# Will this change to a Trainium2 kernel pass its check?

The kernel runs 3 model parts in a row (t5enc, olmod, granited) on the 8 cores of one Trainium2 chip. It is written with Tile and Bass and kept as a source tree under src/, which a build step joins into one file. The check builds it, runs it in the instruction-level simulator with the race detector on, and compares the outputs with a reference. The source before the change passes.

## The change

~~~diff
--- a/src/schedule.py
+++ b/src/schedule.py
@@ -22,9 +22,9 @@
     F01 X2 F02 F03 X3 F04 O4 O5 X4 X5
 """
 FEED_FORWARD = """
-    sent load_down olmod.allocate olmod.load_qkv olmod.load_keys:12 olmod.rows
-    L1 G:0,2 C:2,3 G:2,4 C:4,5 G:4,5 olmod.load_values:1 L2 L3 G:5,7 J0 D0 part:0,0 sent L4 L5 G:7,9 first_rows sent
-    part:0,1 J1 olmod.masks G:9,11 olmod.keys:0 J2 G:11,13 olmod.load_values:5 olmod.keys:1 J3 I0 olmod.x
+    sent olmod.allocate olmod.load_qkv olmod.load_keys:12 olmod.rows
+    L1 G:0,2 C:2,3 G:2,4 C:4,5 G:4,5 olmod.load_values:1 J0 D0 part:0,0 sent L2 L3 G:5,8 first_rows sent
+    part:0,1 L4 L5 J1 olmod.masks G:8,11 olmod.keys:0 J2 G:11,13 olmod.load_values:5 olmod.keys:1 J3 I0 olmod.x
     olmod.turn_x olmod.keys:2 olmod.rotation olmod.queries olmod.keys:3 olmod.squares sent olmod.gain olmod.keys:4
     J4 olmod.keys:5 olmod.new_values olmod.load_values:10 olmod.no_tokens olmod.place_values J5 olmod.keys:6
     olmod.rotate olmod.tables olmod.keys:7,8 olmod.norm_qk olmod.keys:9 olmod.place_qk olmod.keys:10,11
--- a/src/t5enc/loads.py
+++ b/src/t5enc/loads.py
@@ -27,13 +27,10 @@
         L.w_o, ins["w_o"][:, :].rearrange("(r p j) n -> p r j n", p=P, j=2),
         L.w_o[:].rearrange("p (r j) n -> p r j n", j=2),
     )
-    s.run("t5_ffn", [
-        w_o,
-        *(hidden(L, n, m, name) for n in range(len(SLICES)) for m, name in enumerate(("w_gate", "w_up"))),
-    ])
-def down(L):
-    w = by_tile(L.ins["w_down"])
-    L.stream.run("t5_down", [Load(L.w_d, w[:, j, :], L.w_d[:, j, :], hold=1, lanes=5, piece=2048) for j in range(NF)])
+    w_d = by_tile(ins["w_down"])
+    down = [Load(L.w_d, w_d[:, j, :], L.w_d[:, j, :], piece=1024) for j in range(NF)]
+    first, second, last = ([hidden(L, n, m, name) for m, name in enumerate(("w_gate", "w_up"))] for n in range(3))
+    s.run("t5_ffn", [w_o, *first, *second, *down, *last])
 def hidden(L, n, m, name):
     lo, hi = SLICES[n]
     return Load(L.w_gu[n], by_tile(L.ins[name])[:, :, span(lo, hi - lo)], L.w_gu[n][:, m])
--- a/src/t5enc/steps.py
+++ b/src/t5enc/steps.py
@@ -98,7 +98,6 @@
     return {
         "F": lambda ij: up(*divmod(ij, 10)),
         "C": columns,
-        "load_down": lambda: loads.down(L),
         "sent": lambda: L.stream.payload_sent(),
         "L": lambda i: stats.ffn_row(L, i),
         "G": lambda n, m: ffn.ffn_unit(L, ORDER[n:m]),
~~~

## Review

The change moves the w_down loads from their own load_down step into the t5_ffn run, between the second and third hidden slices, and reorders FEED_FORWARD. What do the load functions and the stream calls in src/t5enc/loads.py look like before the change?

~~~text
$ cat -n src/t5enc/loads.py | sed -n '1,60p'
1	from concourse import bass
2	from src.common.base import P
3	from src.common.layout import by_block, by_tile, span
4	from src.common.stream import Load
5	from src.t5enc.config import DC, HALF, HEADS, NB, NF, NT, SLICES, STRIP
6	def x_tile(L, i):
7	    return Load(L.x[i], L.ins["x"][i * P : (i + 1) * P, :])
8	def w_halves(L, name, which):
9	    src = by_block(L.ins[name][:, :], HALF)
10	    w = L.w_qkv[which]
11	    return [Load(w, src[h], w[:, span(h, 1, HALF), :]) for h in range(2)]
12	def first(L):
13	    s, (low, high) = L.stream, w_halves(L, "w_k", 1)
14	    gains = L.ins["g_a"][:].rearrange("(h p j) -> p h j", p=P, j=HALF)
15	    s.vectors("t5_gain", [(L.g_a, L.g_a[:].rearrange("p (h j) -> p h j", j=HALF), gains)])
16	    s.run("t5_x01", [x_tile(L, 0), x_tile(L, 1)])
17	    s.plain(low)
18	    s.run("t5_x2", [x_tile(L, 2)])
19	    s.plain(high)
20	def rest(L):
21	    s, ins = L.stream, L.ins
22	    s.run("t5_x35", [*(x_tile(L, i) for i in range(3, NT)), *w_halves(L, "w_q", 0), *w_halves(L, "w_v", 2)])
23	    strips = [Load(L.bias[h], bass.AP(ins["pos_bias"], h * NB, [[1, P], [1, STRIP]])) for h in range(HEADS)]
24	    with L.nc.allow_non_contiguous_dma(reason="256 gains, 2 per partition"):
25	        s.run("t5_bias", [*strips, Load(L.g_m, ins["g_m"][:].rearrange("(m p) -> p m", p=P))])
26	    w_o = Load(
27	        L.w_o, ins["w_o"][:, :].rearrange("(r p j) n -> p r j n", p=P, j=2),
28	        L.w_o[:].rearrange("p (r j) n -> p r j n", j=2),
29	    )
30	    s.run("t5_ffn", [
31	        w_o,
32	        *(hidden(L, n, m, name) for n in range(len(SLICES)) for m, name in enumerate(("w_gate", "w_up"))),
33	    ])
34	def down(L):
35	    w = by_tile(L.ins["w_down"])
36	    L.stream.run("t5_down", [Load(L.w_d, w[:, j, :], L.w_d[:, j, :], hold=1, lanes=5, piece=2048) for j in range(NF)])
37	def hidden(L, n, m, name):
38	    lo, hi = SLICES[n]
39	    return Load(L.w_gu[n], by_tile(L.ins[name])[:, :, span(lo, hi - lo)], L.w_gu[n][:, m])
40	def residual(L):
41	    x = L.ins["x"][:, :].rearrange("(i p) n -> p i n", p=P)
42	    L.stream.own(L.xs[:], x[:, :, bass.ds(L.kit.rank * DC, DC)])
~~~

The lines show load_down runs t5_down with hold=1, lanes=5, piece=2048 per w_down block, while the change folds these into t5_ffn with piece=1024 and neither hold nor lanes. What do Load's fields mean in src/common/stream.py, and how does run place pieces on lanes and send them?

~~~text
$ cat -n src/common/stream.py | sed -n '1,80p'
1	from contextlib import nullcontext
2	from typing import Any, NamedTuple
3	class Load(NamedTuple):
4	    tile: Any
5	    src: Any
6	    part: Any = None
7	    piece: int | None = None
8	    hold: int = 0
9	    lanes: int = 0
10	class Stream:
11	    LANES = 10
12	    def __init__(self, tc):
13	        self.tc, self.nc = tc, tc.nc
14	        self.ring = [tc.alloc_semaphore(f"lane{n}") for n in range(self.LANES)]
15	        self.lanes, self.lane = self.LANES, -1
16	        self.payloads = tc.alloc_semaphore("payloads")
17	        self.log = []
18	    def run(self, name, loads):
19	        count, done, moves = [0] * self.LANES, {}, []
20	        for load in loads:
21	            self.lanes = load.lanes or self.lanes
22	            lane = self.lane = (self.lane + 1) % self.lanes
23	            moves.append((load, self.ring[lane], count[lane]))
24	            count[lane] += 16
25	            done.setdefault((self.ring[lane], count[lane]), []).append(load.tile)
26	        with self.tc.tile_critical(name=name, done=done) as section:
27	            for load, sem, before in moves:
28	                self._start(load, sem, before)
29	        self.log.append(section.name)
30	    def _start(self, load, sem, before):
31	        sp = self.nc.sync
32	        if load.hold:
33	            sp.wait_ge(self.payloads, load.hold)
34	        if before:
35	            sp.wait_ge(sem, before)
36	        out = load.tile[:] if load.part is None else load.part
37	        kw = {} if load.piece is None else {"max_dma_last_dim": load.piece}
38	        sp.dma_start(out=out, in_=load.src, **kw).then_inc(sem, 16)
39	    def plain(self, *loads):
40	        for load in loads:
41	            kw = {} if load.piece is None else {"max_dma_last_dim": load.piece}
42	            self.log.append(self.nc.sync.dma_start(out=load.part, in_=load.src, **kw).ins.name)
43	    def payload_sent(self):
44	        self.nc.gpsimd.nop().then_inc(self.payloads, 1)
45	    def vectors(self, name, moves, scattered=None):
46	        nc, sem = self.nc, self.tc.alloc_semaphore(name)
47	        tiles = list({id(t): t for t, _, _ in moves}.values())
48	        short = nc.allow_non_contiguous_dma(reason=scattered) if scattered else nullcontext()
49	        with short, self.tc.tile_critical(name=name, done={(sem, 16 * len(moves)): tiles}) as section:
50	            for _, part, src in moves:
51	                nc.scalar.dma_start(out=part, in_=src).then_inc(sem, 16)
52	        self.log.append(section.name)
53	    def own(self, out, src):
54	        self.log.append(self.nc.gpsimd.dma_start(out=out, in_=src).ins.name)
~~~

Lane count and lane position persist between runs (lines 21-22), so dropping lanes=5 may change the lanes of later runs. How does src/schedule.py order the items, and when are banks placed for the t5 feed-forward rings?

~~~text
$ cat -n src/schedule.py | sed -n '1,80p'
1	from src.common.handover import keep_rows
2	from src.common.order import see_all
3	from src.common.script import Runner
4	from src.granited import steps as granited
5	from src.granited.config import B as GRANITED_ROWS
6	from src.olmod import steps as olmod
7	from src.olmod.config import B as OLMOD_ROWS
8	from src.t5enc import plan
9	from src.t5enc import steps as t5enc
10	START = """
11	    B6 T0 U0 B1 T1 U1 B1 K0 T2 R0 K1 E0 R1 U2 E1 T3 K2 R2 E2 U3 T4 K3 R3 U4 E3 T5 K4 R4 K5 E4 U5
12	    R5 E5 Q0 V0
13	"""
14	ATTENTION = """
15	    S0 Q2 S1 Q1 P0 V5 S2 V1 P1 V4 S3 V3 P2 S4 V2 P3 S5 A0 Q3 A1 N0 P4 M0 A2 P5 S6 Q4 S7 A3 N1
16	    Q5 P6 M1 S8 A4 Y0 P7 A5 S9 N2 O0 P8 A6 X0 S10 H1 A7 M2 N3 P9 S11 O1
17	"""
18	LAST_ATTENTION = """
19	    A8 M3 A9 N4 P10 Y3 P11 X1 M4 A10 A11 F00 N5 O2 O3 M5
20	"""
21	FIRST_HIDDEN = """
22	    F01 X2 F02 F03 X3 F04 O4 O5 X4 X5
23	"""
24	FEED_FORWARD = """
25	    sent load_down olmod.allocate olmod.load_qkv olmod.load_keys:12 olmod.rows
26	    L1 G:0,2 C:2,3 G:2,4 C:4,5 G:4,5 olmod.load_values:1 L2 L3 G:5,7 J0 D0 part:0,0 sent L4 L5 G:7,9 first_rows sent
27	    part:0,1 J1 olmod.masks G:9,11 olmod.keys:0 J2 G:11,13 olmod.load_values:5 olmod.keys:1 J3 I0 olmod.x
28	    olmod.turn_x olmod.keys:2 olmod.rotation olmod.queries olmod.keys:3 olmod.squares sent olmod.gain olmod.keys:4
29	    J4 olmod.keys:5 olmod.new_values olmod.load_values:10 olmod.no_tokens olmod.place_values J5 olmod.keys:6
30	    olmod.rotate olmod.tables olmod.keys:7,8 olmod.norm_qk olmod.keys:9 olmod.place_qk olmod.keys:10,11
31	    olmod.scores olmod.load_values:12 olmod.late
32	"""
33	OLMOD = """
34	    load_output load_gate_up:4 softmax t5enc.D:1,0,2 weights values:0,10 t5enc.Z0 t5enc.D:1,2,4 values:10,12
35	    load_gate_up:16 mix t5enc.part:1 t5enc.G:13,17 granited.allocate output t5enc.G:17,21 load_down:6 norm_y t5enc.G:21,22
36	    residual t5enc.G:22,25 residual_rows t5enc.Z1 hidden granited.load_early down t5enc.D2
37	    granited.load_gate_up:0,3 granited.vectors granited.constants granited.keys:0,0,1,2 settle sum t5enc.part:2
38	    granited.own_gains granited.open_x
39	"""
40	GRANITED = """
41	    load_gate_up:0,7 load:0 t5enc.D3 t5enc.part:3 keys:0,3 olmod.norm first_x rope
42	    olmod.result:0 project:0 olmod.result:1 x attend:0 t5enc.Z2 t5enc.D4 load_x out:0 t5enc.Z3 t5enc.D5 mlp:0
43	    load_gate_up:1,7 tables idle:10 down:0 load:1 next:1 keys:1,0,1,2,3 idle:4 project:1 heard t5enc.part:4 t5enc.part:5
44	    attend:1 idle:16 out:1 t5enc.Z4 idle:16
45	    mlp:1 t5enc.Z5 load_gate_up:2,7 tables idle:10 down:1 load:2 next:2 t5enc.rows keys:2,0,1,2,3 idle:4 project:2
46	    attend:2 t5enc.W0 t5enc.W1 t5enc.W2 t5enc.W3 t5enc.W4 t5enc.W5 idle:9 out:2 idle:9 mlp:2 idle:9 down:2
47	"""
48	def program(kit, t5, ol, gr):
49	    ex, arena = kit.ex, kit.arena
50	    run = Runner({
51	        "t5enc": t5enc.steps(t5),
52	        "olmod": olmod.steps(ol) | {"x": lambda: keep_rows(kit.nc, plan.out_rows(t5, OLMOD_ROWS), ol.xn[:])},
53	        "granited": granited.steps(gr) | {"x": lambda: granited.take_x(gr, ol.res[0:GRANITED_ROWS, :])},
54	    })
55	    t5enc.open_layer(t5)
56	    ol.ss_all, gr.before = plan.next_landing(t5, 2 * OLMOD_ROWS), ol
57	    olmod.open_layer(ol)
58	    run("t5enc", START)
59	    t5enc.late_constants(t5)
60	    with ex.block(plan.block(t5)):
61	        plan.attention_banks(t5)
62	        run("t5enc", ATTENTION)
63	        t5.ring = arena.banks("t5enc last attention")
64	        run("t5enc", LAST_ATTENTION)
65	        t5.ring = arena.banks("t5enc first hidden")
66	        run("t5enc", FIRST_HIDDEN)
67	        t5.ring, t5.down_ring, t5.sums_ring = (arena.banks(f"t5enc {n}") for n in ("ffn", "down", "sums"))
68	        run("t5enc", FEED_FORWARD)
69	    t5.ring, t5.down_ring = arena.banks("t5enc late"), arena.banks("t5enc last")
70	    with ex.block(olmod.block(ol, plan.late_landings(t5), 2)):
71	        run("olmod", OLMOD)
72	    with ex.block(granited.block(gr, plan.late_landings(t5), 4)):
73	        run("granited", GRANITED)
74	        see_all(kit.tc, kit.nc.sync, kit.stream.log, ex.log)
75	        run("granited", "finish")
~~~

The lines show the items from FEED_FORWARD run in text order, with rings ffn, down and sums placed just before; the change moves J0, D0 and part:0,0 ahead of L2, L3 and G:5,8. What do the items L, G, J, D, I, part, first_rows and C map to in src/t5enc/steps.py?

~~~text
$ cat -n src/t5enc/steps.py | sed -n '1,80p'
1	from src.common.base import ACTF
2	from src.common.constants import reversal
3	from src.common.layout import span
4	from src.common.matmul import idle
5	from src.common.section import Counters
6	from src.t5enc import attn, down, ffn, loads, plan, qkv, stats, wo
7	from src.t5enc.config import DH, KT_D, NF, ORDER
8	def open_layer(L):
9	    nc = L.nc
10	    plan.allocate(L)
11	    L.ffn_counters = Counters(L.tc, "ffn", "pe", "dve", "act", "mul")
12	    L.ring = L.arena.banks("t5enc start")
13	    loads.first(L)
14	    L.const.first()
15	    nc.scalar.activation(out=L.junk[:, 0:1], in_=L.const.zeros[:, 0:1], func=ACTF.Exp)
16	    idle(nc, L.ring.bank(), L.const.zeros, 8)
17	    nc.gpsimd.memset(L.mhalf[:], -0.5)
18	    L.kit.rank = nc.gpsimd.partition_id()
19	    for col in L.ssqcol:
20	        nc.vector.memset(col[:], 0.0)
21	    nc.vector.memset(L.v[:, :, :, DH : DH + 1], 1.0)
22	    nc.vector.tensor_copy(L.g_af[:], L.g_a[:])
23	    loads.rest(L)
24	def late_constants(L):
25	    for ssq in L.ssq:
26	        L.nc.gpsimd.memset(ssq[:], 0.0)
27	    reversal(L.nc, L.flip[:])
28	    L.const.rest()
29	    loads.residual(L)
30	def start_steps(L):
31	    evacs, first = [], []
32	    def project_k(i):
33	        if i == 0:
34	            first.extend(L.ring.bank() for _ in range(2))
35	            qkv.first_k(L, first, 0, KT_D // 2)
36	        elif i == 1:
37	            qkv.first_k(L, first, KT_D // 2, KT_D)
38	            evacs.extend(lambda n=n, bank=bank: qkv.scale_qk(L, 1, n, bank) for n, bank in enumerate(first))
39	        else:
40	            evacs.append(qkv.project_qk(L, 1, i))
41	    return {
42	        "B": lambda n: idle(L.nc, L.ring.bank(), L.const.zeros, n),
43	        "T": lambda i: qkv.transpose_x(L, i),
44	        "U": lambda i: qkv.row_stats(L, i),
45	        "R": lambda i: stats.row_broadcast(L, L.split[:, i, :], L.rb[:, span(i, 1)]),
46	        "K": project_k,
47	        "E": lambda i: evacs.pop(0)(),
48	        "Q": lambda i: qkv.project_qk(L, 0, i)(),
49	        "V": lambda b: qkv.project_v(L, b)(),
50	    }
51	def attention_steps(L):
52	    def unit(u):
53	        attn.scores(L, u)
54	        attn.softmax(L, u)
55	    def transposes(u):
56	        attn.transpose_p(L, u, 0)
57	        attn.transpose_p(L, u, 1)
58	    def arrive_mix(i, hold=False):
59	        L.ex.arrive(("mix", i), [plan.mix_view(L, i)], hold)
60	    def mix(i):
61	        attn.transpose_mix(L, i)
62	        L.ex.send(("mix", i), plan.mix_view(L, i), L.mixt[i % 2][:])
63	        if i != 1:
64	            arrive_mix(i)
65	    return {
66	        "S": unit,
67	        "P": transposes,
68	        "A": lambda u: attn.attend(L, u),
69	        "N": lambda i: attn.normalize(L, i),
70	        "M": mix,
71	        "H": lambda i: arrive_mix(i, hold=True),
72	        "Y": lambda i: wo.residual_t(L, i),
73	        "V": lambda b: qkv.project_v(L, b)(),
74	        "Q": lambda i: qkv.project_qk(L, 0, i)(),
75	        "O": lambda i: wo.project_o(L, i),
76	        "X": lambda i: wo.send_xy(L, i),
77	    }
78	def feed_forward_steps(L):
79	    later = [lambda: None]
80	    def up(i, j):
~~~

loads.rest runs inside open_layer (line 23), so w_down would now be issued at the kernel's start, long before the attention, while load_down ran in FEED_FORWARD. The map of G, J, D and part was cut at line 80. What do the remaining lines of src/t5enc/steps.py give for these items?

~~~text
$ cat -n src/t5enc/steps.py | sed -n '78,150p'
78	def feed_forward_steps(L):
79	    later = [lambda: None]
80	    def up(i, j):
81	        if j == 0:
82	            stats.ffn_columns(L, 0)
83	            stats.ffn_stats(L, 0)
84	        activate, gate = ffn.ffn_up(L, i, j)
85	        if j == 0:
86	            stats.ffn_row(L, 0)
87	        later.pop()()
88	        activate()
89	        later.append(gate)
90	        if j == 2:
91	            columns(1)
92	        if j == NF - 1:
93	            later.pop()()
94	    def columns(*tiles):
95	        for i in tiles:
96	            stats.ffn_columns(L, i)
97	        stats.ffn_stats(L, tiles[0], len(tiles))
98	    return {
99	        "F": lambda ij: up(*divmod(ij, 10)),
100	        "C": columns,
101	        "load_down": lambda: loads.down(L),
102	        "sent": lambda: L.stream.payload_sent(),
103	        "L": lambda i: stats.ffn_row(L, i),
104	        "G": lambda n, m: ffn.ffn_unit(L, ORDER[n:m]),
105	        "D": lambda i, *banks: down.down(L, i, *banks),
106	        "part": lambda i, *half: down.send(L, i, *half),
107	        "first_rows": lambda: down.first_rows(L),
108	        "J": lambda i: down.residual(L, i),
109	        "Z": lambda i, *part: down.total(L, i, *part),
110	        "I": lambda i: down.arrive_out(L),
111	        "rows": lambda: down.send_rows(L),
112	        "W": lambda i, *n: down.store_out(L, i, *n),
113	    }
114	def steps(L):
115	    return start_steps(L) | attention_steps(L) | feed_forward_steps(L)
~~~

G calls ffn.ffn_unit, J calls down.residual, D calls down.down, and part calls down.send; plan.allocate places the tiles in open_layer. Where does src/t5enc/plan.py place w_d and w_gu, and which other t5 tiles share the zone of w_d?

~~~text
$ cat -n src/t5enc/plan.py | sed -n '1,80p'
1	from src.common.arena import cut
2	from src.common.base import BF16, F32, KIB, N_CORES, P
3	from src.common.exchange import Block
4	from src.t5enc.config import (
5	    DC, DH, HEADS, KT_D, N_HID, N_PB, N_PT, N_SN, N_XY, NEXT, NF, NT, SLICES, SSQ_GROUPS, STRIP, T, D,
6	)
7	MIX_O = 0
8	PART_O = 0
9	SEND_O = 8 * KIB
10	XYRAW_O = 16 * KIB
11	SUM_O = 19 * KIB
12	ROWS_O = 20 * KIB
13	SST_O = ROWS_O + NT * DC * 2
14	LAND = 24 * KIB
15	SN_O = 0
16	PB_O = SN_O + N_SN * T * 4
17	PT_O = PB_O + N_PB * T * 2
18	JUNK_O = PT_O
19	SCRATCH = PT_O + N_PT * T * 2
20	def allocate(L):
21	    a = L.arena
22	    L.all_rows = L.nc.dram_tensor("t5_rows", [T, D], BF16)[:, :]
23	    e, f = a.zone("e"), a.zone("f")
24	    L.land, L.scratch = e("land", [LAND // 2]), f("scratch", [SCRATCH // 2])
25	    L.at_k = e.next
26	    w_k, w_q, w_v = (e(name, [KT_D, DC]) for name in ("w_k", "w_q", "w_v"))
27	    L.w_qkv = [w_q, w_k, w_v]
28	    L.xt, L.xyraw = cut(L.land, 0, [KT_D, T]), cut(L.land, XYRAW_O, [2, T])
29	    L.junk = cut(L.scratch, JUNK_O, [D])
30	    x, xy = a.zone("b"), a.zone("b")
31	    L.x = [x(f"x{i}", [D]) for i in range(NT)]
32	    L.xy = [xy(f"xy{i}", [16 * P]) for i in range(NT)]
33	    weights, down = a.zone("d"), a.zone("c")
34	    L.w_gu = [weights(f"w_gu{lo}", [2, KT_D, (hi - lo) * P]) for lo, hi in SLICES]
35	    L.w_d = down("w_d", [NF, D])
36	    attention(L, a.zone("a"))
37	    strips, ffn = a.zone("g"), a.zone("g")
38	    L.bias = [strips(f"bias{h}", [STRIP]) for h in range(HEADS)]
39	    feed_forward(L, ffn, a.zone("h"))
40	def attention(L, z):
41	    L.w_o = z("w_o", [KT_D, DC])
42	    L.qt, L.kt = z("qt", [2, T]), z("kt", [2, T])
43	    L.rb = z("rb", [T], F32)
44	    L.xs, L.xres = z("xs", [NT, DC]), z("xres", [2, T])
45	    L.mixq = [z(f"mixq{n}", [DC]) for n in range(2)]
46	    L.mixt = [z(f"mixt{n}", [2 * P]) for n in range(2)]
47	    L.xyp = [z(f"xyp{n}", [2 * P]) for n in range(N_XY)]
48	    L.sq = [z(f"sq{n}", [2 * P]) for n in range(N_XY)]
49	    L.ssqcol = [z(f"ssqcol{n}", [32]) for n in range(2)]
50	    L.ssqrow = [z(f"ssqrow{n}", [32 * len(group)]) for n, group in enumerate(SSQ_GROUPS)]
51	    L.v = z("v", [NT, HEADS, DH + 1])
52	    L.flip = z("flip", [P])
53	    L.g_a, L.g_af, L.g_m = z("g_a", [KT_D]), z("g_af", [KT_D], F32), z("g_m", [2])
54	    L.ssx, L.rstd, L.split = z("ssx", [NT], F32), z("rstd", [NT], F32), z("split", [NT, 2])
55	    L.nmax = z("nmax", [2 * 2 * NT], F32)
56	    L.rinv = z("rinv", [NT, HEADS], F32)
57	    z.next = z.hi - 32
58	    L.mhalf = z("mhalf", [1], F32)
59	def feed_forward(L, z, sums):
60	    L.hid = [z(f"hid{n}", [NF * P]) for n in range(N_HID)]
61	    L.gu = [z(f"gu{n}", [2 * P]) for n in range(3)]
62	    L.gl = [z(f"gl{n}", [P]) for n in range(3)]
63	    L.rb2 = [z(f"rb2_{n}", [P], F32) for n in range(N_HID)]
64	    L.sst = cut(L.land, SST_O, [2, 8, 32])
65	    L.sum, L.mine0 = cut(L.land, SUM_O, [DC], F32), cut(L.land, SST_O, [DC])
66	    L.ssq = [sums(f"ssq_in{n}", [8 * 32 * len(group)]) for n, group in enumerate(SSQ_GROUPS)]
67	    L.ssq2, L.rstd2, L.split2 = sums("ssq2", [NT, 8], F32), sums("rstd2", [NT], F32), sums("split2", [NT, 2])
68	def attention_banks(L):
69	    a = L.arena
70	    L.pt_bank, (L.o_bank,), L.s = a.fixed("t5enc exps"), a.fixed("t5enc products"), a.fixed("t5enc scores", 1024)
71	    L.ring = a.banks("t5enc attention")
72	def block(L):
73	    L.mix01 = L.arena.tile("mix01", [P, 2 * 8 * 2 * P], BF16, L.at_k)
74	    free = [L.land[:, LAND // 2 - 16 :], L.mix01[:]]
75	    return Block([*free, *(t[:] for t in (*L.xy, *L.ssq))], 2 * NT + len(SSQ_GROUPS) + 4)
76	def next_landing(L, n):
77	    return cut(L.ssq[0], 0, [n], F32)[0:N_CORES]
78	def late_landings(L):
79	    return [L.land[:, XYRAW_O // 2 : XYRAW_O // 2 + 16], L.all_rows]
80	def mix_view(L, i):
~~~

w_d lies in zone c, w_gu in zone d, and plan.allocate names no other t5 tile in zone c. Which values do src/t5enc/config.py lines give for SLICES, ORDER, N_HID and NF?

~~~text
$ cat -n src/t5enc/config.py | sed -n '1,60p'
1	from src.common.base import EVERY, N_CORES, P
2	T, D, FF = 768, 2048, 5120
3	NT = T // P
4	HEADS, DH = 4, 64
5	DC = D // N_CORES
6	FC = FF // N_CORES
7	KT_D = D // P
8	HALF = KT_D // 2
9	NF = FC // P
10	RMS_EPS = 1e-6
11	NB = 2 * T - 1
12	STRIP = T + (NT - 1) * P
13	N_SN, N_PB, N_PT = 2, 4, 8
14	N_XY = 3
15	N_HID = 5
16	NEXT = 48
17	DVE_ONLY = (1,)
18	SLICES = ((0, 2), (2, 4), (4, 5))
19	ORDER = [(1, j) for j in range(NF)] + [(i, j) for j in range(NF) for i in range(2, NT)]
20	SSQ_GROUPS = ((0,), (1,), (2, 3), (4, 5))
21	SPEC = {
22	    "w_q": (None, EVERY),
23	    "w_k": (None, EVERY),
24	    "w_v": (None, EVERY),
25	    "pos_bias": (EVERY, None),
26	    "w_o": (None, EVERY),
27	    "g_m": (EVERY,),
28	    "w_gate": (None, EVERY),
29	    "w_up": (None, EVERY),
30	    "w_down": (EVERY, None),
31	}
~~~

The tile list shows hid, gu, gl, rb2 as small rings in zone g and ssq tiles in zone h. ffn.ffn_unit and ffn_up write hid and read w_gu. Which engines and counters do src/t5enc/ffn.py lines use for them, and in what order?

~~~text
$ cat -n src/t5enc/ffn.py | sed -n '1,80p'
1	from src.common.base import ACTF, P
2	from src.common.evacuate import times
3	from src.common.matmul import accumulate
4	from src.t5enc.config import KT_D, N_HID, NF
5	from src.t5enc.plan import weights_of, xy_view
6	N_BANKS = 3
7	def gate_and_up(L, i, j, bank):
8	    xy = xy_view(L, i)
9	    for half in range(2):
10	        pairs = [(weights_of(L, half, k, j), xy[:, k // 2, k % 2 * P : (k % 2 + 1) * P]) for k in range(KT_D)]
11	        last = accumulate(L.nc, bank[:, half * P : (half + 1) * P], pairs)
12	    return last
13	def scale(L, gu, bank, rb2):
14	    return times(
15	        L.nc,
16	        gu[:].rearrange("p (h t) -> p h t", h=2),
17	        bank[:, 0 : 2 * P].rearrange("p (h t) -> p h t", h=2),
18	        rb2[:].unsqueeze(1).broadcast_to([P, 2, P]),
19	    )
20	def gelu(L, g, gu):
21	    return L.nc.scalar.activation(out=g[:], in_=gu[:, 0:P], func=ACTF.Gelu_apprx_tanh)
22	def multiply(L, i, j, g, gu):
23	    return times(L.nc, L.hid[i % N_HID][:, j * P : (j + 1) * P], g[:], gu[:, P : 2 * P])
24	def ffn_up(L, i, j):
25	    bank = L.ring.bank()
26	    gate_and_up(L, i, j, bank)
27	    n = NF * i + j
28	    gu, g = L.gu[n % 3], L.gl[n % 3]
29	    def activate():
30	        scale(L, gu, bank, L.rb2[i % N_HID])
31	        gelu(L, g, gu)
32	    return activate, lambda: multiply(L, i, j, g, gu)
33	def ffn_unit(L, todo):
34	    nc, n, c = L.nc, len(todo), L.ffn_counters
35	    banks = [L.ring.bank() for _ in range(min(n, N_BANKS, len(L.ring.places)))]
36	    tiles, slices = {i for i, j in todo}, {j // 2 for i, j in todo}
37	    done = dict(
38	        pe=[*(L.w_gu[n] for n in sorted(slices)), *(L.xy[i] for i in sorted(tiles))],
39	        dve=[*banks, *(L.rb2[i % N_HID] for i in sorted(tiles))],
40	        act=[],
41	        mul=[*L.gu[:n], *L.gl[:n], *(L.hid[i % N_HID] for i in sorted(tiles))],
42	    )
43	    with c.section(**{name: {n: whole} for name, whole in done.items()}):
44	        for k, (i, j) in enumerate(todo):
45	            if k >= len(banks):
46	                c.wait(nc.tensor, "dve", k - len(banks) + 1)
47	            c.step(gate_and_up(L, i, j, banks[k % len(banks)]), "pe")
48	        for k in range(n + 1):
49	            if k < n:
50	                gu = L.gu[k % 3]
51	                if k >= 3:
52	                    c.wait(nc.vector, "mul", k - 2)
53	                c.wait(nc.vector, "pe", k + 1)
54	                c.step(scale(L, gu, banks[k % len(banks)], L.rb2[todo[k][0] % N_HID]), "dve")
55	                c.wait(nc.scalar, "dve", k + 1)
56	                c.step(gelu(L, L.gl[k % 3], gu), "act")
57	            if k > 0:
58	                c.wait(nc.vector, "act", k)
59	                m = k - 1
60	                c.step(multiply(L, *todo[m], L.gl[m % 3], L.gu[m % 3]), "mul")
~~~

Item L calls stats.ffn_row and item C calls stats.ffn_columns and ffn_stats. Which tiles and banks do the lines of src/t5enc/stats.py read and write for rows 1 to 5?

~~~text
$ cat -n src/t5enc/stats.py | sed -n '1,80p'
1	from src.common.base import ALU, P
2	from src.common.matmul import column_to_rows
3	from src.common.norms import by_pow, two_summands
4	from src.t5enc.config import D, N_HID, RMS_EPS
5	from src.t5enc.plan import ssq_view
6	def rstd_of(L, ssq, rstd, split=None):
7	    by_pow(L.nc, rstd, ssq, RMS_EPS, D, L.mhalf[:, 0:1].broadcast_to([P, rstd.shape[1]]))
8	    if split is not None:
9	        two_summands(L.nc.gpsimd, split[:, :, 0], split[:, :, 1], rstd)
10	def row_broadcast(L, split, out_row):
11	    bank = L.ring.bank()
12	    column_to_rows(L.nc, bank[:, 0:P], [split[:, n : n + 1] for n in range(2)], L.const.ident[:])
13	    L.nc.vector.tensor_copy(out_row, bank[:, 0:P])
14	def ffn_columns(L, i):
15	    L.nc.vector.transpose(L.sst[:, i % 2], ssq_view(L, i))
16	def ffn_stats(L, i, tiles=1):
17	    lo, n = i % 2, 8
18	    part = L.sst[:, lo : lo + tiles, :, 0]
19	    while n > 1:
20	        n //= 2
21	        total = L.ssq2[:, i : i + tiles, n : 2 * n]
22	        L.nc.gpsimd.tensor_tensor(total, part[:, :, 0:n], part[:, :, n : 2 * n], ALU.add)
23	        part = total
24	    rstd_of(L, part[:, :, 0], L.rstd2[:, i : i + tiles], L.split2[:, i : i + tiles, :])
25	def ffn_row(L, i):
26	    row_broadcast(L, L.split2[:, i, :], L.rb2[i % N_HID][:])
~~~

By src/t5enc/config.py line 19 ORDER[7] is (4, 0), so the new G:5,8 reads rb2[4] (ffn.py line 54), while L4, which writes it (stats.py line 26), comes later. What do the Tile sources do with a read of a tile not yet written?

~~~text
$ grep -rnE '[Uu]ninit|[Uu]nwritten|not (yet )?written|never written|before (it is |any )?writ|without (a )?(prior )?writ|no writer|read.before' lib/concourse
(library or docs, not printed)
~~~

Which lines of src mention rb2, so that the complete list of its writers and readers is known?

~~~text
$ grep -rnE rb2 src
src/t5enc/stats.py:26:    row_broadcast(L, L.split2[:, i, :], L.rb2[i % N_HID][:])
src/t5enc/plan.py:63:    L.rb2 = [z(f"rb2_{n}", [P], F32) for n in range(N_HID)]
src/t5enc/ffn.py:13:def scale(L, gu, bank, rb2):
src/t5enc/ffn.py:18:        rb2[:].unsqueeze(1).broadcast_to([P, 2, P]),
src/t5enc/ffn.py:30:        scale(L, gu, bank, L.rb2[i % N_HID])
src/t5enc/ffn.py:39:        dve=[*banks, *(L.rb2[i % N_HID] for i in sorted(tiles))],
src/t5enc/ffn.py:54:                c.step(scale(L, gu, banks[k % len(banks)], L.rb2[todo[k][0] % N_HID]), "dve")
~~~

src/t5enc/stats.py line 26 is the list's writer of rb2 and ffn.py line 54 reads it; lib/concourse/bass_interp_rust.pyi line 462 points to a simulator check on unwritten or another tensor's bytes. What does the documentation around it say of when it raises and of the default?

~~~text
$ cat -n lib/concourse/bass_interp_rust.pyi | sed -n '440,490p'
(library or docs, not printed)
~~~

The stub at lib/concourse/bass_interp_rust.pyi says a simulated read of unwritten or another tensor's bytes raises by default; whether the build stops first stays open. G:5,8 reads rb2[4] before L4 writes it. Does the changed kernel stop at that read?

## Verdict

1. The change moves w_down into t5_ffn, issued from open_layer (steps.py line 23), drops load_down, makes G:5,7 G:5,8 and puts L4 and L5 after it.
2. Payload count: load_down held at 1 after the first sent; the new loads hold nothing. FEED_FORWARD still has four sent items, so the later counts keep their steps.
3. Memory of w_d: zone c (plan.py lines 33 and 35), in which plan.allocate names no other t5 tile.
4. Lanes: stream.py lines 19-25 count per run, and lines 34-35 wait for an earlier load of the run on the same lane. How the semaphores restart between runs was not read, so that stays open.
5. D0 and J0 earlier: the exchange order was not read and stays open.
6. Decisive: ORDER (config.py line 19) has five tile 1 entries, then (2,0), (3,0), (4,0). G:5,8 includes (4,0). ffn.py line 54 reads rb2[4 % 5]. The grep shows stats.py line 26 as its writer, through L4, which now follows. Before, L4 preceded G:7,9.
7. By default the simulator raises on a read of unwritten or foreign bytes. Whether the build stops first stays open. Bad read weighs most.

Forecast: bad read.

## The check

~~~text
tile_stack_t5enc_olmod_granited.py: 50 modules, 2306 lines
E   concourse.bass_interp.WorkerFailure: Worker process crashed during simulation: 1 (exit code 1), 2 (exit code 1), 3 (exit code 1), 5 (exit code 1), 6 (exit code 1), 7 (exit code 1), 8 (exit code 1)
E   Worker 1 raised RuntimeError: Attempt to read data for sbuf tensor rb2_4_180 (id: 84) accessed memory that's potentially conflicting with
E     - bias3_164 (debug: Some(OpDebugInfo(OpDebugInfoData { op_name: None, tensorizer_id: None, filename: Some("tile_stack_t5enc_olmod_granited.py"), lineno: Some(68), bass_funcname: Some("common_arena__Arena.tile"), kernel_name: Some("test_tile_stack_t5enc_olmod_granited:timed_kernel"), 
E    [len(self.mem_ids) = 335]
E   caused by RuntimeError: in instruction I-2448: OpDebugInfo(OpDebugInfoData { op_name: None, tensorizer_id: None, filename: Some("tile_stack_t5enc_olmod_granited.py"), lineno: Some(448), bass_funcname: Some("common_evacuate__times"), kernel_name: Some("test_tile_stack_t5enc_olmod_granited:timed_kernel"), 
E   (The other workers' errors are in this exception's `raised`, and on stderr.)
1 failed
~~~

## Finding the cause

The run raised in instruction I-2448 (times, the scale of ffn.py line 54): rb2_4 was read while its bytes were last written by bias3, as G:5,8 comes before L4. Which lines of src/schedule.py now hold L4 and G:5,8?

~~~text
$ grep -rnE 'L4|G:5,8|G:8,11' src/schedule.py
26:    L1 G:0,2 C:2,3 G:2,4 C:4,5 G:4,5 olmod.load_values:1 J0 D0 part:0,0 sent L2 L3 G:5,8 first_rows sent
27:    part:0,1 L4 L5 J1 olmod.masks G:8,11 olmod.keys:0 J2 G:11,13 olmod.load_values:5 olmod.keys:1 J3 I0 olmod.x
~~~

The grep showed src/schedule.py line 26 with L2 L3 G:5,8 and line 27 with L4 L5 after part:0,1, which is too late for tile 4. Does the check pass once L4 stands before G:5,8 and L5 stays before G:8,11?

The message names rb2_4, read in instruction I-2448 (times) on bytes last written by bias3; plan.py line 37 takes zone g for both the bias strips and the feed-forward tiles. ORDER (config.py line 19) puts (1, 0) to (1, 4) at 0 to 4, then (2, 0), (3, 0), (4, 0) at 5, 6, 7. The change widened G:5,7 to G:5,8, so the section includes (4, 0), and ffn.py line 54 reads rb2[4]. Its writer, stats.py line 26 through L4, stands on line 27 of src/schedule.py, after line 26 with G:5,8. The scale was therefore issued before the row broadcast. The widened G:5,8 with L4 moved behind it set the failure off. C:4,5, the statistics of tiles 4 and 5, already stands earlier on line 26.

~~~diff
--- a/src/schedule.py
+++ b/src/schedule.py
@@ -23,8 +23,8 @@
 """
 FEED_FORWARD = """
     sent olmod.allocate olmod.load_qkv olmod.load_keys:12 olmod.rows
-    L1 G:0,2 C:2,3 G:2,4 C:4,5 G:4,5 olmod.load_values:1 J0 D0 part:0,0 sent L2 L3 G:5,8 first_rows sent
-    part:0,1 L4 L5 J1 olmod.masks G:8,11 olmod.keys:0 J2 G:11,13 olmod.load_values:5 olmod.keys:1 J3 I0 olmod.x
+    L1 G:0,2 C:2,3 G:2,4 C:4,5 G:4,5 olmod.load_values:1 J0 D0 part:0,0 sent L2 L3 L4 G:5,8 first_rows sent
+    part:0,1 L5 J1 olmod.masks G:8,11 olmod.keys:0 J2 G:11,13 olmod.load_values:5 olmod.keys:1 J3 I0 olmod.x
     olmod.turn_x olmod.keys:2 olmod.rotation olmod.queries olmod.keys:3 olmod.squares sent olmod.gain olmod.keys:4
     J4 olmod.keys:5 olmod.new_values olmod.load_values:10 olmod.no_tokens olmod.place_values J5 olmod.keys:6
     olmod.rotate olmod.tables olmod.keys:7,8 olmod.norm_qk olmod.keys:9 olmod.place_qk olmod.keys:10,11
~~~

The check likely passes: rb2[4] is written before G:5,8 reads it, and L5 still precedes G:8,11, whose first entry is (5, 0). The semaphore restarts between load runs and the exchange order were not read in full, so a later failure is not ruled out.

~~~text
tile_stack_t5enc_olmod_granited.py: 50 modules, 2306 lines
Relative error of output 0 in the simulator: 4.475e-03
Relative error of output 1 in the simulator: 6.726e-03
Relative error of output 2 in the simulator: 7.565e-03
1 passed
~~~

## Why

In src/t5enc/config.py, ORDER[7] is (4, 0), so the changed G:5,8 includes tile 4, and src/t5enc/ffn.py line 54 scales it by rb2[4]. rb2[4] is written through L4 (src/t5enc/stats.py line 26), which the change put after G:5,8 in src/schedule.py. With N_HID = 5 and six tiles, no other tile's row lands in rb2[4]. The check raised at a read of rb2_4 by times, naming bias3; src/t5enc/plan.py draws both from zone g. Moving L4 alone ahead of G:5,8 made the check pass, with the w_down loads still in t5_ffn and J0, D0 and part:0,0 still early.

In the original source and the passing version L4, the writer of rb2[4], stood before the G item whose ORDER range holds (4, 0); in the failing version it stood after.

Read before the verdict: src/t5enc/loads.py:1-60, src/common/stream.py:1-80, src/schedule.py:1-80, src/t5enc/steps.py:1-80, src/t5enc/steps.py:78-150, src/t5enc/plan.py:1-80, src/t5enc/config.py:1-60, src/t5enc/ffn.py:1-80, src/t5enc/stats.py:1-80, lib/concourse/bass_interp_rust.pyi:440-490.
